# Will this change to a Trainium2 kernel pass its check?

The kernel runs 3 model parts in a row (qformer, siglip, santa) on the 8 cores of one Trainium2 chip. It is written with Tile and Bass and kept as a source tree under src/, which a build step joins into one file. The check builds it, runs it in the instruction-level simulator with the race detector on, and compares the outputs with a reference. The source before the change passes.

## The change

~~~diff
--- a/src/qformer/layer.py
+++ b/src/qformer/layer.py
@@ -47,7 +47,7 @@
         part = source.keys(s, plan, 2, KEYS[0])
         touched = touch(s, 3, plan.w_o[:, 5, 0:384])
         source.pair_weights(s, plan, 0, plan.w_ck)
-        gate = s.gate(part)
+        gate = s.gate(out[1])
         for mark, bank in zip((*out, columns, part, touched), (4, 0, 5, 7, 2, 3)):
             s.banks([mark], bank)
         s.banks([started], *FIRST)
--- a/src/santa/layer.py
+++ b/src/santa/layer.py
@@ -4,23 +4,24 @@
 from src.santa import attention, close, project
 from src.santa.plan import distances
 ROWS = "R p n -> S p R n"
+def prepare(kit, plan):
+    with section(kit, "santa_prepare") as s:
+        s.keep([s.op("pool", (), kit.pool.tensor_copy, plan.norm[:, :, :], plan.norm16[:, :, :])], plan.norm, plan.norm16)
+        s.keep([project.join(s, plan)], plan.w, plan.w_kv)
+        s.keep([s.op("pool", (), kit.pool.memset, plan.q[:, :, :], 0.0)], plan.q)
+        distances(s, plan)
 def columns(kit, plan, wires, received):
     with section(kit, "santa_project") as s:
-        blank = s.op("pool", (), kit.pool.memset, plan.q[:, :, :], 0.0)
-        columns = s.op("pool", (), kit.pool.tensor_copy, plan.norm[:, :, :], plan.norm16[:, :, :])
-        joined = project.join(s, plan)
-        distances(s, plan)
         turned = attention.turn_keys(s, plan, (2, 3, 4, 5), (0, 1, 6, 7))
         keys = attention.keep_keys(s, plan, turned, "act")
         pace(s, 2, 3)
         project.start(s, plan)
-        arrived = project.arrive(s, plan, received, columns)
-        sent = project.project(s, plan, arrived, joined)
+        arrived = project.arrive(s, plan, received)
+        sent = project.project(s, plan, arrived)
         s.keep([sent], plan.sent)
-        s.keep([blank], plan.q)
         s.banks(keys, 0, 1, 6, 7)
         s.banks([sent], 2, 3)
-        s.rest(received, plan.hT, plan.w, plan.w_kv, plan.b, plan.k, plan.kT, plan.norm, plan.norm16)
+        s.rest(received, plan.hT, plan.w, plan.b, plan.k, plan.kT, plan.norm)
         s.rest(kit.consts.eye, kit.consts.ones)
     wires.post("qkv", [scatter(plan.received[:, :, :], plan.sent[:, :], "R (S b) n -> S b R n")])
 def attend(kit, plan, wires):
--- a/src/santa/project.py
+++ b/src/santa/project.py
@@ -6,18 +6,18 @@
 def join(s, plan):
     out = plan.w[:, :, c.COLS :].rearrange("p k (i n) -> p i k n", i=2)
     return s.op("pool", (), s.kit.pool.tensor_copy, out, plan.w_kv[:, :, :, :])
-def arrive(s, plan, received, columns_done):
+def arrive(s, plan, received):
     grouped = received[:, 0:6, :].rearrange("p R (k r) -> p k R r", k=c.TILES)
     marks = []
     for t in range(c.TILES):
-        engine = ("dve", "act", "dve", "act", "dve", "pool", "dve", "act")[t % 8]
+        engine = ("dve", "act")[t % 2 and t != 13]
         out = plan.hT[:, t, :].rearrange("p (R r) -> p R r", r=16)
         cols = plan.norm[:, 0, t : t + 1], plan.norm[:, 1, t : t + 1]
-        marks.append(affine_col(s, engine, out, grouped[:, t, :, :], *cols, [columns_done]))
+        marks.append(affine_col(s, engine, out, grouped[:, t, :, :], *cols))
     return marks
-def project(s, plan, arrived, joined):
+def project(s, plan, arrived):
     out = s.kit.f32(2)[: c.ROWS, : c.COLS + 2 * c.THIN]
     pairs = [(plan.hT[:, t, :], plan.w[:, t, :]) for t in range(c.TILES)]
-    done = chain(s, out, pairs, [joined], start=False, each=arrived)
+    done = chain(s, out, pairs, start=False, each=arrived)
     return copy(s, "dve", plan.sent[:, :], out, [done])
 
--- a/src/schedule.py
+++ b/src/schedule.py
@@ -33,7 +33,7 @@
         stream = Stream(kit, between(loads, vectors, "w_co"))
         wires = Exchange(kit, one.posts())
         start(kit, one, two, three)
-        stream.batch("w_o", flight=4)
+        stream.batch("w_o", flight=5)
         qformer.self_attention(kit, one, wires)
         qformer.source_keys(kit, one, stream)
         qformer.first_close(kit, one, wires, stream)
@@ -49,6 +49,7 @@
         qformer.output(kit, one)
         siglip.feed_forward(kit, two, wires, stream, one.all_y0)
         siglip.hand_over(kit, two, wires, stream, three)
+        santa.prepare(kit, three)
         wires.close()
         wires = Exchange(kit, three.posts(two))
         santa.columns(kit, three, wires, two.all_xn3T)
~~~

## Review

This look reads src/schedule.py to see where santa.prepare, the stream batches and the exchanges stand in program order. Which sections run between the batch of w_o and the new prepare section, and where are the three plans made?

~~~text
$ cat -n src/schedule.py | sed -n '1,80p'
1	from concourse import mybir
2	from concourse.bass import ds
3	from src.common.arena import Arena
4	from src.common.consts import Consts
5	from src.common.exchange import Exchange
6	from src.common.kit import Kit
7	from src.common.matmul import preload
8	from src.common.order import section
9	from src.common.stream import Stream, small
10	from src.qformer import layer as qformer
11	from src.qformer.loads import early_vectors
12	from src.qformer.loads import late_vectors as qformer_vectors
13	from src.qformer.loads import source as qformer_source
14	from src.qformer.plan import Plan as QformerPlan
15	from src.santa import layer as santa
16	from src.santa.loads import late_vectors as santa_vectors
17	from src.santa.loads import source as santa_source
18	from src.santa.plan import Plan as SantaPlan
19	from src.santa.plan import constants as santa_constants
20	from src.siglip import layer as siglip
21	from src.siglip.loads import late_vectors as siglip_vectors
22	from src.siglip.loads import source as siglip_source
23	from src.siglip.plan import Plan as SiglipPlan
24	def run(tc, ins, outs):
25	    with tc.nc.sbuf_tensor("slab", [128, Arena.total()], mybir.dt.uint8), tc.manual_schedule():
26	        kit = Kit(tc, ins, outs, tc.nc.sbuf_base - Arena.total())
27	        kit.consts = Consts(kit)
28	        one = QformerPlan(kit)
29	        two = SiglipPlan(kit, one.end)
30	        three = SantaPlan(kit, two.end)
31	        loads = [*qformer_source(kit, one), *siglip_source(kit, two), *santa_source(kit, three)]
32	        vectors = [*qformer_vectors(kit, one, two.pack), *siglip_vectors(kit, two), *santa_vectors(kit, three)]
33	        stream = Stream(kit, between(loads, vectors, "w_co"))
34	        wires = Exchange(kit, one.posts())
35	        start(kit, one, two, three)
36	        stream.batch("w_o", flight=4)
37	        qformer.self_attention(kit, one, wires)
38	        qformer.source_keys(kit, one, stream)
39	        qformer.first_close(kit, one, wires, stream)
40	        qformer.cross_start(kit, one, wires)
41	        qformer.cross_attention(kit, one, wires, stream, two.pack)
42	        qformer.feed_forward(kit, one, wires, stream, two.pack)
43	        siglip.prepare(kit, two)
44	        qformer.hand_over(kit, one, wires, stream)
45	        wires.close()
46	        wires = Exchange(kit, two.posts(one))
47	        qformer.rows_out(kit, one, wires)
48	        siglip.attend(kit, two, wires, stream, one.all_xn0T)
49	        qformer.output(kit, one)
50	        siglip.feed_forward(kit, two, wires, stream, one.all_y0)
51	        siglip.hand_over(kit, two, wires, stream, three)
52	        wires.close()
53	        wires = Exchange(kit, three.posts(two))
54	        santa.columns(kit, three, wires, two.all_xn3T)
55	        siglip.rows_out(kit, two, wires)
56	        santa.attend(kit, three, wires)
57	        siglip.output(kit, two)
58	        santa.finish(kit, three, wires, two.x2_cols)
59	        wires.close()
60	        santa.output(kit, three)
61	def between(loads, vectors, name):
62	    at = [load[0] for load in loads].index(name) + 1
63	    return [*loads[:at], ("vec2", None, vectors), *loads[at:]]
64	def start(kit, one, two, three):
65	    with section(kit, "start") as s:
66	        zeros = kit.consts.fill(s)
67	        kit.read_half("dve")
68	        read = s.op("dve", (), kit.dve.memset, three.own32[:, ds(kit.half["dve"], 1)], 0.0)
69	        for line, loads in zip(("vec0", "vec1"), early_vectors(kit, one)):
70	            small(s, line, "act", loads)
71	        built = kit.consts.build(s)
72	        preload(s, kit.ACT.Exp, [zeros])
73	        two.pack.clear(s)
74	        blank = s.op("pool", [built], kit.pool.memset, three.all_y2[:, :, :], 0.0)
75	        s.keep([blank], three.all_y2)
76	        s.wait("pool", read)
77	        santa_constants(s, three)
78	    kit.fixed = {id(t) for t in kit.consts.read_only}
~~~

The result showed src/schedule.py lines 49 to 53: santa.prepare lands after siglip.hand_over at line 51 and before wires.close at line 52, and the batch of w_o stands at line 36. This look reads src/common/order.py: how do section, keep, rest, wait and op order accesses between sections?

~~~text
$ cat -n src/common/order.py | sed -n '1,80p'
1	from contextlib import contextmanager
2	ENGINES = ("pe", "act", "dve", "pool")
3	RING = 8
4	VECTORS = 3
5	class Lines:
6	    def __init__(self, tc):
7	        names = [*ENGINES, *(f"load{k}" for k in range(RING)), *(f"vec{k}" for k in range(VECTORS))]
8	        self.semaphores = {name: tc.alloc_semaphore(name) for name in names}
9	        self.gate, self.opened = tc.alloc_semaphore("gate"), 0
10	def whole(tensor):
11	    return tensor[tuple(slice(None) for _ in tensor.shape)]
12	class Section:
13	    def __init__(self, kit, lines, done):
14	        self.kit, self.lines, self.done = kit, lines, done
15	        self.count, self.reached, self.first, self.fixed = {}, {}, None, {}
16	        self.engines = {"pe": kit.pe, "act": kit.act, "dve": kit.dve, "pool": kit.pool, "sp": kit.sp}
17	    def mark(self, line, ins, by=1):
18	        ins.then_inc(self.lines[line], by)
19	        self.count[line] = self.count.get(line, 0) + by
20	        self.first = self.first or (line, self.count[line])
21	        return line, self.count[line]
22	    def wait(self, engine, *marks):
23	        for mark in marks:
24	            line, n = mark
25	            if self.reached.get((engine, line), 0) < n:
26	                self.engines[engine].wait_ge(self.lines[line], n)
27	                self.reached[engine, line] = n
28	    def op(self, engine, after, call, *args, **kwargs):
29	        self.wait(engine, *after)
30	        return self.mark(engine, call(*args, **kwargs))
31	    def gate(self, *marks):
32	        self.wait("pool", *marks)
33	        lines = self.kit.lines
34	        self.kit.pool.nop().then_inc(lines.gate, 1)
35	        lines.opened += 1
36	        return lines.opened
37	    def keep(self, marks, *tensors):
38	        for t in tensors:
39	            if id(t) in self.kit.fixed:
40	                self.fixed[id(t)] = t
41	        for line, n in marks:
42	            more = [whole(t) for t in tensors if id(t) not in self.fixed]
43	            self.done.setdefault((self.lines[line], n), []).extend(more)
44	    def rest(self, *tensors):
45	        self.keep([*self.count.items()], *tensors)
46	    def banks(self, marks, *numbers):
47	        self.keep(marks, *(self.kit.arena.banks[k] for k in numbers))
48	@contextmanager
49	def section(kit, name):
50	    done = {}
51	    with kit.tc.tile_critical(name=name, done=done):
52	        s = Section(kit, kit.lines.semaphores, done)
53	        yield s
54	        s.rest()
55	        if s.fixed:
56	            line, n = s.first
57	            done.setdefault((s.lines[line], n), []).extend(whole(t) for t in s.fixed.values())
~~~

The result showed src/schedule.py line 33 making one Stream over all loads and line 36 starting it. This look reads src/common/stream.py: what does the flight argument of batch bound, and which queue or semaphore counts hang on it?

~~~text
$ cat -n src/common/stream.py | sed -n '1,80p'
1	from src.common.order import RING, section
2	class Stream:
3	    def __init__(self, kit, loads):
4	        self.kit, self.todo, self.turn = kit, list(loads), 0
5	    def batch(self, until, gate=None, flight=RING):
6	        kit, started = self.kit, []
7	        with section(kit, "stream") as s:
8	            if gate is not None:
9	                kit.sp.wait_ge(kit.lines.gate, gate)
10	            name, vectors = None, {}
11	            while name != until:
12	                name, tensor, parts = self.todo.pop(0)
13	                if name.startswith("vec"):
14	                    vectors.setdefault(name, []).extend(t for t, _, _ in parts)
15	                    for _, dst, src in parts:
16	                        s.mark(name, kit.sp.dma_start(dst, src), 16)
17	                    continue
18	                marks = []
19	                for dst, src in parts:
20	                    line = f"load{self.turn % RING}"
21	                    self.turn += 1
22	                    if len(started) >= flight:
23	                        s.wait("sp", started[-flight])
24	                    started.append(s.mark(line, kit.sp.dma_start(dst, src), 16))
25	                    marks.append(started[-1])
26	                s.keep(marks, tensor)
27	            for line, tensors in vectors.items():
28	                s.keep([(line, s.count[line])], *unique(tensors))
29	def unique(tensors):
30	    return {id(tensor): tensor for tensor in tensors}.values()
31	def small(s, line, queue, loads):
32	    for _, dst, src in loads:
33	        mark = s.mark(line, s.engines[queue].dma_start(dst, src), 16)
34	    s.keep([mark], *unique(tensor for tensor, _, _ in loads))
35	def by_rows(name, tensor, src):
36	    return name, tensor, [(tensor[:, :, :], src.rearrange("(k p) n -> p k n", p=128))]
37	def by_blocks(name, tensor, src):
38	    return name, tensor, [(tensor[:, :, :], src.rearrange("(p k) n -> p k n", p=128))]
39	def column(tensor, dst, src):
40	    return tensor, dst, src.rearrange("(p k) -> p k", p=128)
41	def row(tensor, src, at=0):
42	    rows, n = tensor.shape[0], src.shape[0]
43	    src = src.unsqueeze(0)
44	    return tensor, tensor[:, at : at + n], src if rows == 1 else src.to_broadcast([rows, n])
~~~

The result showed src/schedule.py line 30 making SantaPlan with two.end. This look reads src/santa/plan.py: where are norm, norm16, w, w_kv, q and the tiles of distances placed?

~~~text
$ cat -n src/santa/plan.py | sed -n '1,80p'
1	from src.common.arena import BF16, F32
2	from src.common.softmax import Soft
3	from src.santa import config as c
4	class Plan:
5	    def __init__(self, kit, vec_at):
6	        bf = lambda *shape: (list(shape), BF16)
7	        lay = kit.line_up
8	        for name, tensor in {
9	            **lay("a4", {"t_w": bf(128, c.TILES, c.COLS + 2 * c.THIN)}),
10	            **lay("a2", {"w_kv": bf(128, 2, c.TILES, c.THIN)}),
11	            **lay("a3", {"t_k": bf(128, 6, 5, 128), "t_v": bf(128, c.BLOCK, 3, 128)}),
12	            **lay("act", {"t_kT": bf(128, c.BLOCK, c.KEYS), "t_w_o": bf(128, c.TILES, c.COLS)}),
13	            **lay("kv", {"t_hT": bf(128, c.TILES, c.ROWS), "t_q": bf(128, c.BLOCK, 32), "k_row": bf(c.BLOCK, 128)}),
14	            **lay("row", {"t_p": bf(128, 2, c.KEYS), "t_pT": bf(128, 3, c.BLOCK * c.HEADS), "far": bf(2, 6, c.KEYS)}),
15	            **lay(
16	                "wire",
17	                {
18	                    "t_sent": bf(c.ROWS, c.COLS + 2 * c.THIN),
19	                    "received": bf(c.BLOCK, 8, c.COLS + 2 * c.THIN),
20	                    "t_mix": bf(128, c.HEADS * c.BLOCK),
21	                    "t_all_mix": bf(128, 8, c.HEADS * c.BLOCK),
22	                    "t_y2": bf(c.ROWS, c.COLS),
23	                },
24	                at=22080,
25	            ),
26	            **lay("out", {"t_all_y2": bf(c.ROWS, 8, c.COLS)}),
27	        }.items():
28	            setattr(self, name.removeprefix("t_"), tensor)
29	        rows = {"t_b": bf(1, c.COLS + 2 * c.THIN), "t_b_o": bf(1, c.COLS)}
30	        rows |= {"t_norm16": bf(128, 2, c.TILES), "t_norm": ([128, 2, c.TILES], F32)}
31	        rows |= {"own": bf(2, 32), "own32": ([2, 32], F32)}
32	        self.b, self.b_o, self.norm16, self.norm, self.own, self.own32 = lay("vec", rows, vec_at).values()
33	        self.soft = Soft(kit, "sa", "vec", vec_at + 2048, 128, 2)
34	    def posts(self, before):
35	        return {
36	            "y1": [before.all_y1[:, :, :, :]],
37	            "qkv": [self.received[:, :, :]],
38	            "mix": [self.all_mix[:, :, :]],
39	            "y2": [self.all_y2[:, :, :]],
40	        }
41	def constants(s, plan):
42	    pool = s.kit.pool
43	    own = plan.own32[:, :].rearrange("p (j g) -> p j g", j=2)
44	    blank = s.op("pool", (), pool.memset, own, 0.0)
45	    select = {"out": own, "in_": own, "compare_op": s.kit.ALU.not_equal, "fill": 1.0, "base": 0}
46	    made = s.op("pool", [blank], pool.affine_select, **select, pattern=[[-1, 2], [0, 16]], channel_multiplier=1)
47	    done = s.op("pool", [made], pool.tensor_copy, plan.own[:, :], plan.own32[:, :])
48	    s.keep([done], plan.own, plan.own32)
49	def distances(s, plan):
50	    pool, new = s.kit.pool, plan.far[:, :, c.PAST :]
51	    s.op("pool", (), pool.memset, plan.far[:, :, : c.PAST], 0.0)
52	    blank = s.op("pool", (), pool.memset, new, c.FAR)
53	    select = {"out": new, "in_": new, "compare_op": s.kit.ALU.not_equal, "fill": 0.0, "base": 0}
54	    select |= {"pattern": [[2, 6], [-1, c.BLOCK]], "channel_multiplier": 1}
55	    s.keep([s.op("pool", [blank], pool.affine_select, **select)], plan.far)
~~~

The result showed src/schedule.py line 38 calling qformer.source_keys with the stream. This look reads src/qformer/layer.py: what are out, part and gate in the section that the change edits, and what hangs on the gate?

~~~text
$ cat -n src/qformer/layer.py | sed -n '1,75p'
1	from src.common.exchange import gather, scatter
2	from src.common.matmul import pace, preload, touch, warm
3	from src.common.order import section
4	from src.qformer import close, cross, fold, mlp, scalars, selfattn, source
5	from src.siglip import config as after
6	ROWS = "R p n -> S p R n"
7	FIRST = (6, 1)
8	def self_attention(kit, plan, wires):
9	    consts = kit.consts
10	    with section(kit, "self_attention") as s:
11	        warm(s, 7, 7)
12	        biased = scalars.self_attention(s, plan, 6)
13	        for engine in ("act", "dve"):
14	            s.wait(engine, biased)
15	        warm(s, 2, 7)
16	        turned = selfattn.turn(s, plan)
17	        scores, v_0, v_1 = selfattn.project(s, plan, turned)
18	        evacs = [source.turn(s, plan, 0, 2, "act")]
19	        exps, v_1 = selfattn.soften(s, plan, scores, v_1)
20	        def fill(h):
21	            if h == 0:
22	                evacs.append(source.turn_rest(s, plan, 0, 3, "dve"))
23	            if h == 2:
24	                evacs.append(source.turn(s, plan, 1, 7, "dve"))
25	        marks, turned, mixed = selfattn.mix(s, plan, exps, (v_0, v_1), fill)
26	        out = [evac() for evac in evacs]
27	        for mark, bank in zip(out, (2, 3, 7)):
28	            s.banks([mark], bank)
29	        s.banks(turned, 4, 0, 5)
30	        s.keep(mixed, plan.mix1)
31	        s.banks([mixed[0]], 6)
32	        s.banks([mixed[1]], 1)
33	        s.keep([marks[2]], plan.xs, plan.x, plan.xqT, plan.xsT, plan.w_q, plan.w_k, plan.w_v)
34	        s.keep([marks[2]], plan.q_a, plan.q_b, plan.k_a, plan.k_b)
35	        s.keep([marks[2]], plan.v, plan.p, plan.pT)
36	        s.rest(plan.mem, plan.memT, plan.cols_self, *plan.soft.tensors, consts.eye, consts.ones)
37	    wires.post("mix1", [gather(plan.all1[:, :, :], plan.mix1[:, :], ROWS)])
38	KEYS = range(0, 6), range(6, 11)
39	THIRD = range(0, 9), range(9, 11)
40	def source_keys(kit, plan, stream):
41	    with section(kit, "source_keys") as s:
42	        out = [source.turn(s, plan, 2, 4, "act")()]
43	        started = close.residual(s, FIRST, plan.b_o, plan.x)
44	        out += [source.turn(s, plan, 3, 0, "dve")(), source.turn_rest(s, plan, 2, 5, "dve")()]
45	        columns = scalars.first_close(s, plan, 7)
46	        s.wait("pe", *out)
47	        part = source.keys(s, plan, 2, KEYS[0])
48	        touched = touch(s, 3, plan.w_o[:, 5, 0:384])
49	        source.pair_weights(s, plan, 0, plan.w_ck)
50	        gate = s.gate(part)
51	        for mark, bank in zip((*out, columns, part, touched), (4, 0, 5, 7, 2, 3)):
52	            s.banks([mark], bank)
53	        s.banks([started], *FIRST)
54	        s.keep([started], plan.x, plan.b_o, kit.consts.eye, kit.consts.ones)
55	        s.rest(plan.mem, plan.memT, plan.w_ck, plan.w_2, plan.w_o, kit.consts.zeros)
56	    stream.batch("w_cq", gate)
57	def first_close(kit, plan, wires, stream):
58	    with section(kit, "first_close") as s:
59	        picked = close.pick(s, plan, plan.all1)
60	        paired = source.pair_weights(s, plan, 1, plan.w_cv)
61	        projected = close.project(s, plan, FIRST, plan.mixT, plan.w_o, picked)
62	        gate, keys = s.gate(projected[1]), []
63	        ahead = lambda: keys.append(source.keep_keys(s, plan, 2, source.keys(s, plan, 2, KEYS[1])))
64	        fill = lambda: source.third_head(s, plan, 4, THIRD[0], [paired])
65	        normed = close.norm(s, plan, FIRST, (0, 3), projected, plan.x1T, plan.cols_a, fill, ahead)
66	        out = source.keep_third(s, plan, 4, source.third_head(s, plan, 4, THIRD[1]))
67	        s.keep(keys, plan.ck_a)
68	        s.banks(keys, 2)
69	        s.keep(out[:1], plan.ck_b)
70	        s.keep(out[1:], plan.v_2)
71	        s.banks(out, 4)
72	        s.keep([normed[2], normed[5]], plan.x1T)
73	        s.banks([normed[2]], 0)
74	        s.banks([normed[5]], 3)
75	        s.banks([normed[2], normed[5]], *FIRST)
~~~

The results showed gates numbered in program order by order.py lines 34 to 36, so the edit at qformer/layer.py line 50 leaves every number alone. This look reads src/siglip/layer.py, imported at src/schedule.py line 20: what do feed_forward and hand_over, which stand just before the new section, use and keep?

~~~text
$ cat -n src/siglip/layer.py | sed -n '1,80p'
1	from src.common.exchange import gather, scatter
2	from src.common.matmul import pace, preload, touch, warm
3	from src.common.order import section
4	from src.santa import attention as keys_ahead
5	from src.santa import config as after
6	from src.siglip import attention, close, fold, mlp
7	from src.siglip import config as c
8	def prepare(kit, plan):
9	    with section(kit, "siglip_scalars") as s:
10	        s.op("pool", (), kit.pool.tensor_copy, plan.norm_a[:, :, :], plan.norm_a16[:, :, :])
11	        s.rest(plan.norm_a, plan.norm_a16)
12	def attend(kit, plan, wires, stream, received):
13	    with section(kit, "siglip_attention") as s:
14	        pace(s, 6, 0)
15	        arrived = attention.arrive(s, plan, received)
16	        gate = s.gate(arrived[0])
17	        q_out, k_out, v_done, scored = attention.project(s, plan, arrived)
18	        turned, exps, mixed = attention.attend(s, plan, scored, v_done)
19	        evacuated, copied = attention.send_copies(s, plan, mixed)
20	        s.keep(copied, plan.mix_a, plan.mix_b)
21	        for n, bank in enumerate((1, 2, 5, 6)):
22	            s.banks([turned[n]], bank)
23	        s.banks([evacuated[0]], 4)
24	        s.banks([evacuated[1]], 3)
25	        s.banks([exps[3]], 7, 0)
26	        s.keep(arrived[-2:], received)
27	        s.rest(plan.hT, plan.w_q, plan.w_k, plan.w_v, plan.q, plan.k, plan.v, plan.p, plan.pT)
28	        s.rest(plan.norm_a, plan.pack.cols, *plan.soft.tensors)
29	        s.rest(kit.consts.eye)
30	    stream.batch("w_up of siglip", gate)
31	    thin = scatter(plan.all_b[:, :], plan.mix_b[:, :, :], "R i S n -> S (R i) n")
32	    wires.post("mix3", [scatter(plan.all_a[:, :, :], plan.mix_a[:, :, :], "R p S n -> S p R n"), thin])
33	def feed_forward(kit, plan, wires, stream, all_y0):
34	    rows, sums, banks = (5, 6, 7), (3, 4, 2), (6, 7, 0, 1, 5)
35	    stream.batch("w_o of santa", kit.lines.opened + 1)
36	    with section(kit, "siglip_feed_forward") as s:
37	        preload(s, kit.ACT.Gelu_apprx_tanh)
38	        picked = close.pick(s, plan, all_y0)
39	        close.residual(s, plan, rows, picked)
40	        mlp.start(s, plan, sums)
41	        touch(s, 0, plan.w_o[:, 8, 0:384])
42	        arrived = close.first(s, plan, 0)
43	        s.gate(arrived)
44	        projected = close.project(s, plan, rows)
45	        kept, normed = close.norm(s, plan, rows, (0, 1, 7), projected, lambda: warm(s, 10, 1))
46	        hid = [mlp.up(s, plan, 0, banks[0], each=normed), mlp.up(s, plan, 1, banks[1])]
47	        mlp.residual(s, plan, sums, kept)
48	        for m in range(2, c.HIDDEN_TILES):
49	            hid.append(mlp.up(s, plan, m, banks[m % 5], [hid[m - 5]] if m >= 5 else ()))
50	            mlp.down(s, plan, m - 2, sums, hid[m - 2])
51	        for m in (c.HIDDEN_TILES - 2, c.HIDDEN_TILES - 1):
52	            summed = mlp.down(s, plan, m, sums, hid[m])
53	        out = mlp.finish(s, plan, sums, summed)
54	        s.keep(out, plan.part)
55	        for mark, bank in zip(out, sums):
56	            s.banks([mark], bank)
57	        s.banks([hid[-1]], *banks)
58	        s.rest(plan.x1, plan.xn, plan.hmT, plan.hid, plan.all_a, plan.all_b, plan.w_o, plan.w_up, plan.w_down)
59	        s.rest(all_y0, plan.x, plan.b_o, plan.b_down, plan.pack.cols, *plan.stats.tensors)
60	        s.rest(kit.consts.eye, kit.consts.power, kit.consts.eye4, kit.consts.ones, kit.consts.ones4, kit.consts.zeros)
61	    wires.post("parts3", [scatter(plan.parts[:, :], plan.part[:, :], "R (S r) n -> S (R r) n")])
62	def hand_over(kit, plan, wires, stream, next_plan):
63	    with section(kit, "siglip_fold") as s:
64	        preload(s, kit.ACT.Exp)
65	        turned = keys_ahead.turn_keys(s, next_plan, (0, 1), (6, 7))
66	        pace(s, 3, 0)
67	        summed, rows = fold.rows(s, plan, (3, 4, 2))
68	        gate = s.gate(summed[0])
69	        s.keep(summed[2:], plan.parts)
70	        pace(s, 11, 1)
71	        keys = keys_ahead.keep_keys(s, next_plan, turned, "act")
72	        done = fold.hand_over(s, plan, 5, after.EPS, rows)
73	        s.keep([done], plan.xn3T)
74	        s.keep(rows, plan.y1)
75	        s.banks(rows, 3, 4, 2)
76	        s.banks([done], 5)
77	        s.banks(keys, 6, 7)
78	        s.rest(plan.y1, plan.wide, next_plan.k, next_plan.kT, *plan.stats.tensors[:4])
79	        s.rest(kit.consts.fold, kit.consts.eye, kit.consts.power)
80	    stream.batch("w_q of santa", gate)
~~~

This look reads src/siglip/plan.py, imported at src/schedule.py line 23: which siglip tiles lie on the zones kv, row, a4, a2 and vec, where santa's q, far, w, w_kv and norm lie?

~~~text
$ cat -n src/siglip/plan.py | sed -n '1,51p'
1	from src.common.arena import BF16, F32
2	from src.common.norm import Stats
3	from src.common.softmax import Soft
4	from src.common.vectors import Pack
5	from src.siglip import config as c
6	class Plan:
7	    def __init__(self, kit, vec_at):
8	        bf = lambda *shape: (list(shape), BF16)
9	        lay = kit.line_up
10	        for name, tensor in {
11	            **lay("a4", {f"w_{n}": bf(128, c.TILES, c.COLS) for n in "qkv"}),
12	            **lay("a2", {"s_w_o": bf(128, c.TILES, c.DIM)}),
13	            **lay("a1", {"s_w_up": bf(128, c.TILES, c.HIDDEN)}),
14	            **lay("a0", {"s_w_down": bf(128, c.HIDDEN_TILES, c.DIM)}),
15	            **lay(
16	                "act",
17	                {
18	                    "hT": bf(128, c.TILES, c.POSITIONS),
19	                    "s_q": bf(c.HEAD, c.HEADS, c.POSITIONS),
20	                    "s_k": bf(c.HEAD, c.HEADS, c.POSITIONS),
21	                    "s_v": bf(128, 2, 3 * c.HEAD),
22	                    "s_p": bf(128, 4, c.POSITIONS),
23	                    "s_pT": bf(128, c.HEADS, 2, c.POSITIONS),
24	                },
25	            ),
26	            **lay("kv", {"s_xn": bf(128, c.DIM), "hmT": bf(128, c.TILES, c.HALF), "s_hid": bf(128, c.HIDDEN_TILES, c.HALF)}),
27	            **lay("row", {"x": bf(128, c.ONCE), "x1": bf(128, c.DIM), "wide": bf(16, 2048)}),
28	            **lay("wire", {"s_mix_a": bf(128, 8, c.HALF), "s_mix_b": bf(c.THIN, 8, c.HALF), "s_all_a": bf(128, 8, c.HALF),
29	                           "s_all_b": bf(128, c.HALF), "s_part": bf(128, c.DIM), "s_parts": bf(128, c.DIM)}, at=22080),
30	            **lay("wire", {"xn3T": bf(128, 256), "all_xn3T": bf(128, 8, 256), "x2_cols": bf(128, 256),
31	                           "y1_wide": bf(16, 2048), "y1": bf(32, c.DIM)}),
32	        }.items():
33	            setattr(self, name.removeprefix("s_"), tensor)
34	        self.all_y1 = kit.nc.dram_tensor("all_y1", [2, 8, 16, c.DIM], BF16)
35	        self.pack = Pack(kit, "pack", vec_at, c.PACKED)
36	        at = vec_at + Pack.size(sum(c.PACKED.values()))
37	        vectors = {"s_b_o": bf(1, c.DIM), "s_b_down": bf(1, c.DIM)}
38	        vectors |= {"s_norm_a16": bf(128, 2, c.TILES), "s_norm_a": ([128, 2, c.TILES], F32)}
39	        self.b_o, self.b_down, self.norm_a16, self.norm_a = lay("vec", vectors, at).values()
40	        at += 2 * 2 * c.DIM + 64 + 96
41	        self.soft = Soft(kit, "ss", "vec", at, 128, 4)
42	        self.stats = Stats(kit, "sn", "vec", at + Soft.size(4), 128, 6)
43	        self.end = at + Soft.size(4) + Stats.size(6)
44	    def posts(self, before):
45	        return {
46	            "y0": [before.all_y0[:, :, :]],
47	            "mix3": [self.all_a[:, :, :], self.all_b[:, :]],
48	            "parts3": [self.parts[:, :]],
49	            "xn3": [self.all_xn3T[:, :, :]],
50	            "cols3": [self.x2_cols[:, :]],
51	        }
~~~

The results showed siglip's hT on act, xn and hid on kv, and x, x1 and wide on row in src/siglip/plan.py lines 18 to 27, with the row tiles wide, x and x1 closed by rest in siglip/layer.py lines 58, 59 and 78. The hazards to settle are the bytes of q, far, w and norm, the earlier gate, five loads in flight, and the order on pool. Which docs lines state the rules of done?

~~~text
$ grep -rnE 'tile_critical|done=|manual_schedule' docs
(library or docs, not printed)
~~~

The docs grep pointed to 02-tile.md lines 118 to 176 on critical sections. This look reads them: how may sections share a semaphore?

~~~text
$ cat -n docs/trainium-docs/programming-models/02-tile.md | sed -n '116,182p'
(library or docs, not printed)
~~~

The result showed that with done Tile holds back a body instruction until earlier work, from ahead of the section, on the tensors it accesses is finished, and at the section's edges orders tiles that alloc_sbuf_tensor_at placed on shared bytes under different names. This core's increment of a listed semaphore is held back while the section before has not reached its count on it; stream sections list their load semaphores (order.py line 54), so these are ordered over batches. Stream.py lines 20 to 24 cycle eight load semaphores over batches. This look reads src/qformer/loads.py: in which order are the loads issued, and which of them fall in the first batch up to w_o and in the batch up to w_cq?

~~~text
$ cat -n src/qformer/loads.py | sed -n '1,32p'
1	from src.common.stream import by_blocks, by_rows, row
2	from src.qformer import config as c
3	def early_vectors(kit, plan):
4	    ins = kit.ins
5	    rows = lambda *names: [row(getattr(plan, name), ins["qformer_" + name]) for name in names]
6	    return rows("b_k", "b_q", "b_v"), rows("b_ck", "g_a", "b_a", "b_cq", "b_cv", "b_o")
7	def source(kit, plan):
8	    ins = kit.ins
9	    load = lambda order, name: order(name, getattr(plan, name), ins["qformer_" + name])
10	    yield "x", plan.xs, [(plan.xs[:, :, :], ins["qformer_x"].rearrange("(i p) n -> p i n", p=128))]
11	    yield from (load(by_blocks, name) for name in ("w_k", "w_q", "w_v"))
12	    yield load(by_blocks, "mem")
13	    yield load(by_blocks, "w_ck")
14	    yield "w_o", plan.w_o, mix_rows(plan.w_o, ins["qformer_w_o"])
15	    yield load(by_blocks, "w_cv")
16	    yield load(by_blocks, "w_cq")
17	    yield "w_co", plan.w_co, mix_rows(plan.w_co, ins["qformer_w_co"])
18	    yield load(by_blocks, "w_up")
19	    yield load(by_rows, "w_down")
20	def late_vectors(kit, plan, pack):
21	    ins = kit.ins
22	    yield from pack.load_flat("b_up", ins["qformer_b_up"])
23	    for name in ("b_co", "b_down", "g_m", "b_m", "g_c", "b_c"):
24	        yield row(getattr(plan, name), ins["qformer_" + name])
25	def mix_rows(dst, src):
26	    grouped = src.rearrange("(g j) n -> j g n", j=c.COLS)
27	    pairs = src.rearrange("(j h r) n -> h r j n", h=2, r=c.COLS)
28	    return [
29	        (dst[:, 0:4, :], grouped[0:128, :, :]),
30	        (dst[0:64, 4:6, :], pairs[0, 128:192, :, :]),
31	        (dst[64:128, 4:6, :], pairs[1, 128:192, :, :]),
32	    ]
~~~

The results showed plan tiles mem, memT, w_ck, w_2, w_o and x used by the section source_keys. This look reads src/qformer/plan.py: at which zones and offsets do the tiles of the first two batches lie?

~~~text
$ cat -n src/qformer/plan.py | sed -n '1,80p'
1	from src.common.arena import BF16, F32
2	from src.common.norm import Stats
3	from src.common.softmax import Soft
4	from src.qformer import config as c
5	class Plan:
6	    def __init__(self, kit):
7	        bf = lambda *shape: (list(shape), BF16)
8	        lay = kit.line_up
9	        for name, tensor in lay(
10	            "act",
11	            {
12	                "xs": bf(128, 2, c.DIM),
13	                "x": bf(128, c.DIM),
14	                "xqT": bf(128, c.TILES, c.HALF),
15	                "w_q": bf(128, c.TILES, c.COLS),
16	                "w_k": bf(128, c.TILES, c.COLS),
17	                "w_v": bf(128, c.TILES, c.COLS),
18	                "xsT": bf(128, c.TILES, c.POSITIONS),
19	                "q_a": bf(128, c.HALF),
20	                "q_b": bf(64, c.HALF),
21	                "k_a": bf(128, c.POSITIONS),
22	                "k_b": bf(64, c.POSITIONS),
23	                "v": bf(128, 2, c.COLS),
24	                "p": bf(128, c.HEADS, c.POSITIONS),
25	                "pT": bf(128, c.HEADS * 2, c.HALF),
26	            },
27	        ).items():
28	            setattr(self, name, tensor)
29	        wide = {"cp": bf(128, c.HEADS, c.SOURCE), "cpT": bf(128, c.HEADS * 8, c.HALF)}
30	        self.cp, self.cpT = lay("act", wide, at=3 * c.DIM * 2).values()
31	        self.mem = kit.place("mem", "a0", 0, [128, 4, c.SOURCE_DIM])
32	        after = {"memT": bf(128, c.SOURCE_TILES, c.OWN), "w_2": bf(128, c.SOURCE_TILES, 128), "v_2": bf(128, c.OWN)}
33	        self.memT, self.w_2, self.v_2 = lay("a1", after).values()
34	        self.w_ck, self.w_cv, self.w_o, self.w_co = lay(
35	            "a2",
36	            {
37	                "w_ck": bf(128, c.SOURCE_TILES, c.COLS),
38	                "w_cv": bf(128, c.SOURCE_TILES, c.COLS),
39	                "w_o": bf(128, c.TILES, c.DIM),
40	                "w_co": bf(128, c.TILES, c.DIM),
41	            },
42	        ).values()
43	        self.w_up, self.w_down = lay("a3", {"w_up": bf(128, c.TILES, c.HIDDEN), "w_down": bf(128, c.TILES, c.DIM)}).values()
44	        self.ck_a, self.ck_b, self.cv = lay(
45	            "kv", {"ck_a": bf(128, 2, c.OWN), "ck_b": bf(64, 2, c.OWN), "cv": bf(128, 8, c.COLS)}
46	        ).values()
47	        self.w_cq, self.mixT, self.xn, self.x1T, self.x2T, self.hid, self.cq_a, self.cq_b = lay(
48	            "row",
49	            {
50	                "w_cq": bf(128, c.TILES, c.COLS),
51	                "mixT": bf(128, c.TILES, c.HALF),
52	                "xn": bf(128, c.DIM),
53	                "x1T": bf(128, c.TILES, c.HALF),
54	                "x2T": bf(128, c.TILES, c.HALF),
55	                "hid": bf(128, c.TILES, c.HALF),
56	                "cq_a": bf(128, c.HALF),
57	                "cq_b": bf(64, c.HALF),
58	            },
59	        ).values()
60	        self.rows, self.wide = lay("act", {"rows0": ([32, c.DIM], F32), "wide0": bf(32, c.NEXT)}, at=12288).values()
61	        self.wire(kit)
62	        self.vectors(kit)
63	    def wire(self, kit):
64	        bf = lambda *shape: (list(shape), BF16)
65	        placed = kit.line_up(
66	            "wire",
67	            {
68	                "mix1": bf(128, c.COLS),
69	                "all1": bf(128, 8, c.COLS),
70	                "mix2": bf(128, c.COLS),
71	                "all2": bf(128, 8, c.COLS),
72	                "part": bf(128, c.DIM),
73	                "parts": bf(128, c.DIM),
74	                "xn0T": bf(128, 32 * c.NEXT // 128),
75	                "all_xn0T": bf(128, 8, 32 * c.NEXT // 128),
76	                "y0": bf(32, c.DIM),
77	                "all_y0": bf(128, 2, c.DIM),
78	            },
79	        )
80	        for name, tensor in placed.items():
~~~

The results showed w_cv and w_cq alone in the second batch, on a2 and row, and the flight edit at schedule.py line 36 touching only stream.py lines 22 and 23. This look lists each use of far, q, norm, norm16, w_kv and w of santa's plan: does any access lie outside santa's files?

~~~text
$ grep -rnE 'plan\.(far|q|norm|norm16|w_kv|w)\b' src
src/santa/layer.py:9:        blank = s.op("pool", (), kit.pool.memset, plan.q[:, :, :], 0.0)
src/santa/layer.py:10:        columns = s.op("pool", (), kit.pool.tensor_copy, plan.norm[:, :, :], plan.norm16[:, :, :])
src/santa/layer.py:20:        s.keep([blank], plan.q)
src/santa/layer.py:23:        s.rest(received, plan.hT, plan.w, plan.w_kv, plan.b, plan.k, plan.kT, plan.norm, plan.norm16)
src/santa/layer.py:38:        s.rest(plan.received, plan.q, plan.k_row, plan.kT, plan.v, plan.p, plan.pT, plan.own, plan.far)
src/santa/project.py:7:    out = plan.w[:, :, c.COLS :].rearrange("p k (i n) -> p i k n", i=2)
src/santa/project.py:8:    return s.op("pool", (), s.kit.pool.tensor_copy, out, plan.w_kv[:, :, :, :])
src/santa/project.py:15:        cols = plan.norm[:, 0, t : t + 1], plan.norm[:, 1, t : t + 1]
src/santa/project.py:20:    pairs = [(plan.hT[:, t, :], plan.w[:, t, :]) for t in range(c.TILES)]
src/santa/plan.py:50:    pool, new = s.kit.pool, plan.far[:, :, c.PAST :]
src/santa/plan.py:51:    s.op("pool", (), pool.memset, plan.far[:, :, : c.PAST], 0.0)
src/santa/plan.py:55:    s.keep([s.op("pool", [blank], pool.affine_select, **select)], plan.far)
src/santa/attention.py:34:        q_out = copy(s, "dve", plan.q[:, i::2, 16 * i : 16 * i + 16], by_pair[:, i, :, :], [flipped], scale=c.SCALE)
src/santa/attention.py:41:        chain(s, out, [(plan.own[:, :], plan.far[:, m, :])], stop=False)
src/santa/attention.py:46:        marks.append(chain(s, out, [(plan.q[:, b, :], plan.kT[:, b, :]) for b in (2 * m, 2 * m + 1)], start=False))
src/santa/loads.py:11:    yield "w_kv of santa", plan.w_kv, [(plan.w_kv[:, i, :, :], blocks(name)) for i, name in enumerate(("w_k", "w_v"))]
src/santa/loads.py:12:    yield "w_q of santa", plan.w, [(plan.w[:, :, 0 : c.COLS], blocks("w_q"))]
src/santa/loads.py:16:        yield column(plan.norm16, plan.norm16[:, i, :], ins["santa_" + name])
src/siglip/layer.py:27:        s.rest(plan.hT, plan.w_q, plan.w_k, plan.w_v, plan.q, plan.k, plan.v, plan.p, plan.pT)
src/siglip/attention.py:23:        q_out = add_col(s, "dve", plan.q[:, h, :], at, pack.col("b_q", h, DIMS), [q_done], c.SCALE)
src/siglip/attention.py:36:        out, q = s.kit.f32(bank)[:, 0:256], plan.q[:, h, i * 128 : (i + 1) * 128]
~~~

The grep listed far, q, norm, norm16, w_kv and w in santa's files, apart from siglip/layer.py and siglip/attention.py, whose q is siglip's own. The collective exit behind a section was not read. Does the changed kernel pass?

## Verdict

1. The change opens a gate after out[1], allows five first-batch loads in flight, moves santa's norm, join, q and far work into its own Pool section, and takes arrive's two Pool tiles off Pool: tile 5 goes to act, tile 13 to dve.
2. Gate: order.py 31-36 keeps its number. It frees w_cv and w_cq (loads.py 15-16), on a2 behind w_ck and at the head of row. Tile's done rules still order those bytes and hold load increments until the earlier count is complete.
3. Flight: stream.py 22-23 makes the sixth load wait for the first. The batch has nine loads on eight semaphores, and the ninth, again on load0, starts after the fourth finished.
4. Lost marks: columns_done and joined ordered norm and w inside one section. Now prepare keeps norm, norm16, w, w_kv, q and far at their Pool marks, and Tile adds waits to act, dve and PE instructions reading them. santa_project no longer touches w_kv, norm16, q or far.
5. Bytes: q and far lie over siglip's kv and row tiles; siglip/layer.py 58, 59 and 78 list those tiles. Placed under different names, they are aliases that Tile orders at the edges of the sections.
6. Weightiest, Pool order: prepare waits for the w_q batch, whose gate precedes it in siglip_fold, so no cycle appears. The collective's exit was not read; its risk stays open but small, likely harmless.
7. Each tile still gets the same arithmetic. It passes.

Forecast: passes.

## The check

~~~text
tile_stack_qformer_siglip_santa.py: 40 modules, 1853 lines
Relative error of output 0 in the simulator: 4.841e-03
Relative error of output 1 in the simulator: 5.892e-03
Relative error of output 2 in the simulator: 6.663e-03
1 passed
~~~

## What the pass rests on

The check printed 1 passed, so the changed kernel passes. The order that replaced the mark joined is now the done entry of w in the section santa_prepare. Does listing w one Pool count too early, at the mark of the norm copy, bring out an unordered read of w in santa_project?

The chain in santa/project.py lost its wait on joined. What orders its PE reads of plan.w behind the Pool copy in join is now the value under which santa_prepare lists plan.w in done: the Pool mark of join. The patch lists plan.w and plan.w_kv one count lower, at the mark of the norm copy. PE should then wait for the w_q load and that lower count, so nothing orders its reads of columns 256 to 287 of w behind join, and the race detector should report a RaceCondition on w between Pool and PE.

~~~diff
--- a/src/santa/layer.py
+++ b/src/santa/layer.py
@@ -7,7 +7,7 @@
 def prepare(kit, plan):
     with section(kit, "santa_prepare") as s:
         s.keep([s.op("pool", (), kit.pool.tensor_copy, plan.norm[:, :, :], plan.norm16[:, :, :])], plan.norm, plan.norm16)
-        s.keep([project.join(s, plan)], plan.w, plan.w_kv)
+        s.keep([("pool", project.join(s, plan)[1] - 1)], plan.w, plan.w_kv)
         s.keep([s.op("pool", (), kit.pool.memset, plan.q[:, :, :], 0.0)], plan.q)
         distances(s, plan)
 def columns(kit, plan, wires, received):
~~~

Data race: the build should succeed, and the simulator should stop with RaceCondition on santa's t_w, the Pool tensor_copy of join against a PE matmul of the chain in santa_project.

~~~text
tile_stack_qformer_siglip_santa.py: 40 modules, 1853 lines
E   concourse.bass_interp.WorkerRaceCondition: Worker process crashed during simulation: 2 (exit code 1), 3 (exit code 1), 4 (exit code 1), 5 (exit code 1), 6 (exit code 1), 7 (exit code 1), 8 (exit code 1)
E   Worker 2 raised bass_rust.RaceCondition: Single-core race (core 1)
E   READ(timed_kernel/t_w_224) without proper synchronization with prior op WRITE(timed_kernel/t_w_224) which is Pool instruction #27, but this READ is only synchronized with Pool instructions through #26.
E   Prior Instruction I-2335 :  PL TensorCopy wait:S[load4]>=80 out=[dt.bfloat16@timed_kernel/t_w_224_set+256:[[4608, 128], [16, 2], [288, 16], [1, 16]]] in=[dt.bfloat16@timed_kernel/w_kv_225_set:[[512, 128], [1, 512]]]  update:S[pool]++1 layer=timed_kernel
E   Current Instruction I-2403 :  PE Matmult wait:S[pool]>=20 out=[dt.float32@bank2_set:[[512, 96], [1, 288]]] in=[dt.bfloat16@timed_kernel/t_w_224_set:[[4608, 128], [1, 288]], dt.bfloat16@timed_kernel/t_hT_230_set:[[1536, 128], [1, 96]]] start_tensor_calc=False stop_tensor_calc=False tile_size=(128, 128) tile_position=(0, 0)  layer=timed_kernel
E   Prior WRITE AP: PhysicalAccessPattern(ap=[[4608, 128], [16, 2], [288, 16], [1, 16]], offset=256, dtype=dt.bfloat16, dynamic_ap_info=None, memref='timed_kernel/t_w_224', memsetref='timed_kernel/t_w_224_set', shape_register=None, bass_ap=None)
E   Current READ AP: PhysicalAccessPattern(ap=[[4608, 128], [1, 288]], offset=0, dtype=dt.bfloat16, dynamic_ap_info=None, memref='timed_kernel/t_w_224', memsetref='timed_kernel/t_w_224_set', shape_register=None, bass_ap=None)
E   Shadow view of prior WRITE:1516
E   Shadow view of current READ:1555
E   Prior Instruction Traceback:
E     File "test_sim_stack_qformer_siglip_santa.py", line 1161, in test_tile_stack_qformer_siglip_santa
E       _rtest()
E     File "test_sim_stack_qformer_siglip_santa.py", line 867, in test_tile_stack_qformer_siglip_santa
E       _ret = tile_stack_qformer_siglip_santa_kernel(tc, ins, outs)
E     File "src/main.py:6, in tile_stack_qformer_siglip_santa_kernel
E       schedule__run(tc, ins, outs)
E     File "src/schedule.py:52, in schedule__run
E       santa_layer__prepare(kit, three)
E     File "src/santa/layer.py:10, in santa_layer__prepare
E       s.keep([("pool", santa_project__join(s, plan)[1] - 1)], plan.w, plan.w_kv)
E     File "src/santa/project.py:8, in santa_project__join
E       return s.op("pool", (), s.kit.pool.tensor_copy, out, plan.w_kv[:, :, :, :])
E     File "src/common/order.py:30, in op
E       return self.mark(engine, call(*args, **kwargs))
E   Current Instruction Traceback:
E     File "test_sim_stack_qformer_siglip_santa.py", line 1161, in test_tile_stack_qformer_siglip_santa
E       _rtest()
E     File "test_sim_stack_qformer_siglip_santa.py", line 867, in test_tile_stack_qformer_siglip_santa
E       _ret = tile_stack_qformer_siglip_santa_kernel(tc, ins, outs)
E     File "src/main.py:6, in tile_stack_qformer_siglip_santa_kernel
E       schedule__run(tc, ins, outs)
E     File "src/schedule.py:55, in schedule__run
E       santa_layer__columns(kit, three, wires, two.all_xn3T)
E     File "src/santa/layer.py:20, in santa_layer__columns
E       sent = santa_project__project(s, plan, arrived)
E     File "src/santa/project.py:21, in santa_project__project
E       done = common_matmul__chain(s, out, pairs, start=False, each=arrived)
E     File "src/common/matmul.py:10, in common_matmul__chain
E       ins = s.kit.pe.matmul(out, lhs_t, rhs, start=start and i == 0, stop=stop and i == last)
E   caused by RuntimeError: in instruction I-2403: OpDebugInfo(OpDebugInfoData { op_name: None, tensorizer_id: None, filename: Some("tile_stack_qformer_siglip_santa.py"), lineno: Some(264), bass_funcname: Some("common_matmul__chain"), kernel_name: Some("test_tile_stack_qformer_siglip_santa:timed_kernel"), 
E   (The other workers' errors are in this exception's `raised`, and on stderr.)
1 failed
~~~

## Why

The passing version drops the chain's in-body wait on joined in src/santa/project.py. In its place, santa_prepare in src/santa/layer.py keeps plan.w and plan.w_kv at join's own mark on the semaphore pool. The try that kept both tiles one count lower failed with RaceCondition on t_w: the PE Matmult in chain waited for pool>=20 and was synchronized with Pool only through instruction #26, while join's TensorCopy was #27. That bears out the kept count as what orders this read. The runs do not isolate the marks of norm, q and far, the earlier gate, flight=5, or the engines of arrive's tiles 5 and 13.

In these versions the chain's read of w held behind join's own count, waited for in the section or kept in done, and failed where done named one count fewer.

Read before the verdict: src/schedule.py:1-80, src/common/order.py:1-80, src/common/stream.py:1-80, src/santa/plan.py:1-80, src/qformer/layer.py:1-75, src/siglip/layer.py:1-80, src/siglip/plan.py:1-51, docs/trainium-docs/programming-models/02-tile.md:116-182, src/qformer/loads.py:1-32, src/qformer/plan.py:1-80.
